# Will this change to a Trainium2 kernel pass its check?

The kernel runs 3 model parts in a row (commandr, nemotron, minicpmd) on the 8 cores of one Trainium2 chip. It is written with Tile and Bass and kept as a source tree under src/, which a build step joins into one file. The check builds it, runs it in the instruction-level simulator with the race detector on, and compares the outputs with a reference. The source before the change passes.

## The change

~~~diff
--- a/src/commandr/attention.py
+++ b/src/commandr/attention.py
@@ -13,7 +13,7 @@
         self.s, self.e = {}, {}
     def scores(self, i, heads, n):
         q, keys = self.qkv.qT, (i + 1) * P
-        s = self.k.bank(n, "scores")
+        s = self.k.bank("scores", at=n)
         for x, h in enumerate(heads):
             accumulate(self.k, s[:, x * keys : (x + 1) * keys], [(q[:, h, token_tile(i)], self.qkv.kT[:, :keys])])
         self.s[i, heads[0]] = s[:, : len(heads) * keys].rearrange("p (h k) -> p h k", h=len(heads))
@@ -44,7 +44,7 @@
         k, v = self.k, self.qkv.v
         if not hasattr(self, "mix"):
             self.mix = k.tile("mix", [P, HEADS, T])
-        o = k.bank(n, "weigh")
+        o = k.bank("weigh", at=n)
         for i in range(TT):
             accumulate(k, o[:, token_tile(i)], [(v[:, j, :], self.pT[:, h, block_of(i, j), :]) for j in range(i + 1)])
         copy = k.act.copy if h % 2 == 0 else k.dve.tensor_copy
--- a/src/commandr/mlp.py
+++ b/src/commandr/mlp.py
@@ -5,13 +5,11 @@
 class Mlp:
     def __init__(self, k, norm):
         self.k, self.norm, self.acc = k, norm, {}
-    def gate_bank(self, m):
-        return 2 + m % 2
     def project(self, kind, m, c0=0, c1=KC, alloc=True):
         group = group_of(m)
         col, per = (m - GROUPS[group][0]) * P, KC // PARTS[group]
         if alloc and c0 == 0:
-            self.acc[kind, m] = self.k.bank(self.gate_bank(m) if kind == "g" else 7, kind)
+            self.acc[kind, m] = self.k.bank(kind, i=m)
         return accumulate(
             self.k, self.acc[kind, m][:, :T],
             [(self.k.w[kind, group, c // per][:, c % per, col : col + P], self.norm.hT[c // 8][:, c % 8, :])
@@ -30,8 +28,8 @@
         self.k.dve.tensor_tensor(hid_out, self.s_s[:], u[:], op=ALU.mult)
     def hidden(self, m, hid_out, scale=False):
         k, group, norm = self.k, group_of(m), self.norm
-        gate = self.acc["g", m] = k.bank(self.gate_bank(m), "g")
-        up = self.acc["u", m] = k.bank(6 + (m + 1) % 2, "u")
+        gate = self.acc["g", m] = k.bank("g", i=m)
+        up = self.acc["u", m] = k.bank("u", i=m)
         g_s, s_s, u_s = (self.scratch(name) for name in ("g_s", "s_s", "u_s"))
         w = {kind: [k.w[kind, group, part][:] for part in range(PARTS[group])] for kind in "gu"}
         hT = [t[:] for t in norm.hT]
--- a/src/commandr/norm.py
+++ b/src/commandr/norm.py
@@ -24,14 +24,14 @@
         self.g_rows = k.tile("g_rows", [KG, D // KG])
         k.stream.rows(k.act, self.g_rows[:], k.ins["g_a"][:].rearrange("(b f) -> b f", b=KG))
     def spread_gain(self, n):
-        self.g_turned = self.k.bank(n, "gain", (P, 8, KG), BF16)
+        self.g_turned = self.k.bank("gain", (P, 8, KG), BF16, at=n)
         columns_of_rows(self.k, self.g_turned, self.g_rows, 8)
     def keep_gain(self):
         turned = self.g_turned[:].rearrange("p c b -> p b c")
         self.k.act.copy(self.g_f[:], turned)
         self.k.dve.tensor_copy(self.g[:], turned.unsqueeze(3).to_broadcast([P, KG, 8, RUN]))
     def warm_up(self, n, count, on=None):
-        keep_warm(self.k, count, self.k.bank(n, "warm")[:], on=None if on is None else on[:, :512])
+        keep_warm(self.k, count, self.k.bank("warm", at=n)[:], on=None if on is None else on[:, :512])
     def total(self, i, dve, act):
         k, xt = self.k, self.k.x[i]
         xc = self.xc[i] = k.tile(f"xc{i % 2}", [P, D])
@@ -54,7 +54,7 @@
     def centred(self, i):
         return self.xc[i][:].rearrange("t (b p c) -> t b c p", b=KG, c=8)
     def turn(self, i, b, n):
-        tp = self.tp[i, b] = self.k.bank(n, "xT", (P, 8, P), BF16)
+        tp = self.tp[i, b] = self.k.bank("xT", (P, 8, P), BF16, at=n)
         turn(self.k, [(tp[:, j, :], self.centred(i)[:, b, j, :]) for j in range(8)])
     def turn_dve(self, i, b):
         xT, xv = self.k.tile("xT", [P, 8, P]), self.centred(i)
@@ -81,7 +81,7 @@
     def split(self):
         self.spread.split(self.rstd[:])
     def broadcast(self, n):
-        bc = self.k.bank(n, "rstd_bc")
+        bc = self.k.bank("rstd_bc", at=n)
         self.spread.spread(bc[:, :T])
         self.k.dve.tensor_copy(self.rstd_bc[:], bc[:, :T])
     def take_power(self):
--- a/src/commandr/output.py
+++ b/src/commandr/output.py
@@ -12,8 +12,8 @@
         self.k, self.wino = k, wino
         self.all, self.sent = {}, {}
     def open(self):
-        self.wino.open_banks(OWN, ((0, 1), (4, 5)))
-        self.acc = self.k.bank(3, "mix2")
+        self.wino.open_banks(OWN)
+        self.acc = self.k.bank("mix2")
     def pairs(self, h, i, cols=slice(0, NO), cores=range(N_CORES)):
         return [(self.all[h][:, r, token_tile(i)], self.k.wo[h][:, r, cols]) for r in cores]
     def readers(self, h, instructions):
@@ -39,7 +39,6 @@
     def keep(self):
         self.x_mix = self.k.tile("x_mix", [P, NO], F32)
         self.k.dve.tensor_tensor(self.x_mix[:], self.acc[:], self.k.xres["xres2"][:, 0, :], op=ALU.add)
-LAST_BANKS = {2: (2, 3), 3: (6, 7), 4: (0, 1), 5: (2, 4)}
 class Down:
     def __init__(self, k, wino, mix):
         self.k, self.wino, self.mix = k, wino, mix
@@ -57,7 +56,7 @@
         return [self.wino.banks[g, i][:] for i in range(2)]
     def first_tiles_theirs(self, ready, behind):
         k, wino = self.k, self.wino
-        wino.open_banks(PARTNER, ((2, 3), (6, 7)))
+        wino.open_banks(PARTNER)
         self.common = k.tile("common_sums", [P, 3, HALF_N], F32)
         self.rest = k.tile("rest", [P, 2, 2, HALF_N], F32)
         sent = [k.tile(f"sent{g}", [P, 2, 2, HALF_N]) for g in PARTNER]
@@ -115,7 +114,7 @@
         return [(self.hid_all[m][:, r, token_tile(2)], self.k.wd[m][:, r, cols]) for m in range(FC) for r in range(DIE)]
     def last_tile_theirs(self, n):
         k, (_, first, width) = self.k, PIECES[n]
-        acc = k.bank(LAST_BANKS[n][0], f"theirs{n}")
+        acc = k.bank("theirs", i=n)
         sent, out = k.tile(f"sent{n}", [P, 1, width]), acc[:, :width]
         pairs = self.last_tile(slice(first, first + width))
         sum_and_store(k, f"their_piece{n}", [(pairs, out, lambda: k.dve.tensor_copy(sent[:, 0], out))], [acc],
@@ -124,7 +123,7 @@
     def finish(self, n, got):
         k, (_, first, width) = self.k, PIECES[n]
         rest = self.mix.x_mix[:, first : first + width]
-        acc = k.bank(LAST_BANKS[n][1], f"piece{n}")
+        acc = k.bank("piece", i=n)
         own, out = k.tile(f"fin_own{n}", [P, 1, width]), acc[:, :width]
         pairs = self.last_tile(slice(NO + first, NO + first + width))
         sum_and_store(
--- a/src/commandr/pair.py
+++ b/src/commandr/pair.py
@@ -2,7 +2,6 @@
 from src.common.base import ACT, ALU, F32, P
 from src.commandr.config import T
 HALF_T = T // 2
-PAIR_BANKS = {"g": (0, 1, 3, 4), "u": (5, 6, 2, 7)}
 PAIR_PLACES = {1: (0, 0), 6: (0, 1), 2: (1, 0), 3: (1, 1), 5: (2, 0), 4: (2, 1), 7: (3, 0)}
 class Pair:
     def __init__(self, k, norm):
@@ -29,7 +28,7 @@
         seven.form(self.k, "T", [self.weights(kind)])
     def half(self, kind, out=None):
         k, rstd = self.k, self.norm.rstd_bc
-        banks = [k.bank(b, f"pair_{kind}") for b in PAIR_BANKS[kind]]
+        banks = k.space.all_banks(f"pair_{kind}")
         product = lambda n: banks[PAIR_PLACES[n][0]][:, HALF_T * PAIR_PLACES[n][1] : HALF_T * (PAIR_PLACES[n][1] + 1)]
         scratch = k.tile("pair_scratch", [P, 4, HALF_T], F32)
         value = k.tile(f"pair_{kind}", [P, 2, 2, HALF_T], F32)
--- a/src/commandr/plan.py
+++ b/src/commandr/plan.py
@@ -1,4 +1,4 @@
-from src.common.arena import SMALL_END, family, in_kb
+from src.common.arena import SMALL_END, Plan, family, in_kb
 from src.common.base import KB
 _SMALL = 198.5
 _PLACES = {
@@ -28,4 +28,11 @@
            | family("fin", 0, 0, 38, 40.25, 42.5, 44.5) | family("fin_own", 28, 29, 182.5, 182.78125, 183.0625, 183.3125))
 PLACES = in_kb(_PLACES | _PIECES)
 SMALL = (int(_SMALL * KB) + 768, SMALL_END)
+BANKS = {
+    "q": (0, 2, 4), "kv": (1, 3, 5),
+    "g": (2, 3), "u": (7, 6), "pair_g": (0, 1, 3, 4), "pair_u": (5, 6, 2, 7),
+    "products0": (2, 3), "products1": (6, 7), "products2": (0, 1), "products3": (4, 5), "mix2": (3,),
+    "theirs": (0, 2, 2, 6), "piece": (1, 4, 3, 7),
+}
+PLAN = Plan(PLACES, SMALL, BANKS)
 
--- a/src/commandr/products.py
+++ b/src/commandr/products.py
@@ -1,7 +1,6 @@
 from src.common import seven
 from src.common.base import N_CORES, P
 from src.commandr.config import FC, NO, token_tile
-GROUPS_N = 4
 GROUP_N = NO // 2
 HALF_N = GROUP_N // 2
 PARTNER, OWN = (0, 1), (2, 3)
@@ -11,10 +10,9 @@
 class Products:
     def __init__(self, k):
         self.k, self.s, self.t, self.banks = k, {}, {}, {}
-    def open_banks(self, groups, numbers):
-        for g, pair in zip(groups, numbers):
-            for i in range(2):
-                self.banks[g, i] = self.k.bank(pair[i], f"products{g}")
+    def open_banks(self, groups):
+        for g in groups:
+            self.banks[g, 0], self.banks[g, 1] = self.k.space.all_banks(f"products{g}")
     def product(self, g, n):
         i, k = {2: (0, 0), 3: (0, 1), 1: (0, 2), 6: (0, 3), 4: (1, 0), 5: (1, 2), 7: (1, 3)}[n]
         return self.banks[g, i][:, HALF_N * k : HALF_N * (k + 1)]
--- a/src/commandr/qkv.py
+++ b/src/commandr/qkv.py
@@ -17,14 +17,14 @@
         return self.norm.hT[g][:, c, token_tile(i)]
     def project_kv(self, i, g, k=True, v=True):
         if (i, "kv") not in self.acc:
-            self.acc[i, "kv"] = self.k.bank(2 * i + 1, "kv")
+            self.acc[i, "kv"] = self.k.bank("kv", i=i)
         part = slice(0 if k else 1, 2 if v else 1)
         accumulate(self.k, self.acc[i, "kv"][:, part.start * P : part.stop * P],
                    [(self.activations(i, g, c), self.k.wkv[g][:, part, c, :]) for c in range(8)],
                    first=k and g == 0, last=v and g == KG - 1)
     def project_q(self, i, g, c0=0, c1=8):
         if (i, "q") not in self.acc:
-            self.acc[i, "q"] = self.k.bank(2 * i, "q")
+            self.acc[i, "q"] = self.k.bank("q", i=i)
         accumulate(self.k, self.acc[i, "q"][:],
                    [(self.activations(i, g, c), self.k.wq[g][c // 4][:, c % 4, :]) for c in range(c0, c1)],
                    first=g + c0 == 0, last=g == KG - 1 and c1 == 8)
@@ -55,7 +55,7 @@
             k.dve.tensor_tensor(rot[:, h0 : h0 + n, :], a[:, :n].rearrange("p h i e -> p h (i e)"),
                                 b[:, :n].rearrange("p h i e -> p h (i e)"), op=ALU.add)
     def transpose(self, i, n):
-        tp = self.k.bank(n, "rotT", (P, HEADS + 1, P), BF16)
+        tp = self.k.bank("rotT", (P, HEADS + 1, P), BF16, at=n)
         turn(self.k, [(tp[:, h, :], self.rot[i][:, h, :]) for h in (HEADS, *range(HEADS))])
         self.k.act.copy(self.kT[:, token_tile(i)], tp[:, HEADS, :])
         self.k.dve.tensor_copy(self.qT[:, :, token_tile(i)], tp[:, :HEADS, :])
--- a/src/commandr/schedule.py
+++ b/src/commandr/schedule.py
@@ -8,12 +8,12 @@
 from src.commandr.norm import Norm
 from src.commandr.output import Collect, Down, Mix
 from src.commandr.pair import Pair
-from src.commandr.plan import PLACES, SMALL
+from src.commandr.plan import PLAN
 from src.commandr.products import Products
 from src.commandr.qkv import Qkv
 class Commandr(Layer):
     def __init__(self, program, out):
-        super().__init__(program, "commandr", PLACES, SMALL, out)
+        super().__init__(program, "commandr", PLAN, out)
         self.x, self.w, self.wkv, self.wq, self.wo, self.wd, self.xres = [None] * TT, {}, {}, {}, {}, {}, {}
         self.norm = Norm(self)
         self.qkv = Qkv(self, self.norm)
@@ -54,7 +54,7 @@
         mlp.hidden(2, self.own[0][:], scale=True)
         for h, n in zip(HEAD_LIST, (0, 1, 4, 5)):
             att.weigh(h, n)
-        self.last_ex = Exchange(self, self.gathered([5, 6]), sems=(0, 0), stream="b", count_own=1)
+        self.last_ex = Exchange(self, self.gathered([5, 6]), sems=(0, 0), stream="last hidden", count_own=1)
         for h in HEAD_LIST:
             self.mix.sent[h] = self.ex.gather(2 + h, att.mix[:, h, :])
         self.ex.to_die([2 + HEADS], [self.own[0][:]])
@@ -114,7 +114,7 @@
         down.sums(2)
     def first_tiles_theirs(self):
         self.last_ex.own_sends_out()
-        self.fin = Collect(self, stream="c")
+        self.fin = Collect(self, stream="output")
         for n, sent in enumerate(self.down.first_tiles_theirs(ready=3, behind=(1, 1, 1, 1, 0, 0, 0))):
             self.fin.ex.to_partner(n, sent)
         self.fin.ex.close()
--- a/src/common/arena.py
+++ b/src/common/arena.py
@@ -1,5 +1,6 @@
 from collections import deque
 from math import prod
+from typing import NamedTuple
 from concourse import mybir
 from src.common.base import BF16, F32, KB, P
 SBUF_BYTES = 212736
@@ -17,16 +18,18 @@
     return {f"{name}{n}": at for n, at in enumerate(places)}
 def in_kb(places):
     return {name: int(kb * KB) for name, kb in places.items()}
+class Plan(NamedTuple):
+    places: dict
+    small: tuple
+    banks: dict
 class Arena:
     def __init__(self, ctx, tc):
         self.sbuf = ctx.enter_context(tc.sbuf_pool(name="arena", bufs=1))
         self.psum = ctx.enter_context(tc.psum_pool(name="banks", bufs=1))
-    def space(self, owner, places, small):
-        return Space(self, owner, places, small)
 class Space:
-    def __init__(self, arena, owner, places, small):
-        self.arena, self.owner, self.places = arena, owner, dict(places)
-        self.next, self.end = small
+    def __init__(self, arena, owner, plan):
+        self.arena, self.owner, self.places, self.banks = arena, owner, dict(plan.places), plan.banks
+        self.next, self.end = plan.small
     def tile(self, name, shape, dtype=BF16):
         size = prod(shape[1:]) * mybir.dt.size(dtype)
         if name not in self.places:
@@ -37,11 +40,14 @@
         assert at % ALIGN == 0 and at + size <= SBUF_BYTES, f"{self.owner}: {name} at {at}, {size} bytes"
         key = f"{self.owner}_{name}"
         return self.arena.sbuf.tile(list(shape), dtype, name=key, tag=key, offset=at)
-    def bank(self, n, name, shape=(P, 512), dtype=F32):
+    def bank(self, name, shape=(P, 512), dtype=F32, i=0, at=None):
+        n = self.banks[name][i % len(self.banks[name])] if at is None else at
         key = f"{self.owner}_{name}"
         return self.arena.psum.tile(list(shape), dtype, name=key, tag=f"bank{n}_{key}", offset=n * BANK_BYTES)
-    def turns(self, *banks):
-        return Turns(self, banks)
+    def all_banks(self, name):
+        return [self.bank(name, i=i) for i in range(len(self.banks[name]))]
+    def turns(self, name):
+        return Turns(self, self.banks[name])
 class Turns:
     def __init__(self, space, banks):
         self.space, self.free, self.kept = space, deque(banks), {}
@@ -51,7 +57,7 @@
             self.kept[name] = n
         else:
             self.free.append(n)
-        return self.space.bank(n, name, shape, dtype)
+        return self.space.bank(name, shape, dtype, at=n)
     def drop(self, name):
         self.free.append(self.kept.pop(name))
 
--- a/src/common/constants.py
+++ b/src/common/constants.py
@@ -1,8 +1,8 @@
-from src.common.arena import SBUF_BYTES, SMALL_END
-from src.common.base import ALU, BF16, F32, P
+from src.common.arena import SBUF_BYTES, SMALL_END, Plan, Space
+from src.common.base import ALU, F32, P
 class Constants:
     def __init__(self, arena, nc):
-        space = arena.space("shared", {}, (SMALL_END, SBUF_BYTES))
+        space = Space(arena, "shared", Plan({}, (SMALL_END, SBUF_BYTES), {}))
         self.zero = space.tile("zero", [P, 512])
         nc.vector.memset(self.zero[:], 0.0)
         self.ident = space.tile("ident", [P, P])
--- a/src/common/norms.py
+++ b/src/common/norms.py
@@ -32,16 +32,16 @@
         n = r.shape[0]
         k.pe.matmul(out, lhsT=k.c.ones[0:n, 0 : out.shape[0]], rhs=r, start=i == 0, stop=i == len(rows) - 1,
                     skip_group_check=True)
-def spread_by_diagonals(k, name, values, bank):
+def spread_by_diagonals(k, name, values, i=0):
     rows, n, tiles = values.shape
     columns = n * tiles
     parts = k.tile(f"{name}_parts", [rows, 2, columns])
     split(k.dve, values.rearrange("t s a -> t (s a)"), [parts[:, 0], parts[:, 1]])
     blocks = k.tile(name, [rows, 2, columns, rows])
-    for i in range(2):
-        diagonals(k, blocks[:, i], parts[:, i])
-    out = k.bank(bank, "spread")[:, 0 : columns * rows]
-    spread(k, out, *(blocks[:, i].rearrange("t s i -> t (s i)") for i in range(2)))
+    for part in range(2):
+        diagonals(k, blocks[:, part], parts[:, part])
+    out = k.bank("spread", i=i)[:, 0 : columns * rows]
+    spread(k, out, *(blocks[:, part].rearrange("t s i -> t (s i)") for part in range(2)))
     return out.rearrange("p (s t) -> p s t", s=n)
 class SpreadByRows:
     TERMS = 3
@@ -57,7 +57,7 @@
         split(self.k.pool, values, [self.terms[:, s, :] for s in range(n)], self.k.tile("left", [rows, tiles], F32)[:])
     def rows(self, bank):
         rows, n, tiles = self.shape
-        turned = self.k.bank(bank, "rows", (n * tiles, rows), BF16)
+        turned = self.k.bank("rows", (n * tiles, rows), BF16, at=bank)
         turn(self.k, [(turned[:], self.terms[:].rearrange("p s i -> p (s i)"))])
         self.row_terms = self.k.tile("rows", [n * tiles, tiles, rows])
         for j in range(tiles):
--- a/src/common/program.py
+++ b/src/common/program.py
@@ -1,4 +1,4 @@
-from src.common.arena import Arena
+from src.common.arena import Arena, Space
 from src.common.constants import Constants
 from src.common.matmul import keep_warm
 from src.common.order import Pipeline, Section
@@ -12,13 +12,13 @@
         self.pipe = Pipeline(tc)
         self.ranks = {}
 class Layer:
-    def __init__(self, program, name, places, small, out):
+    def __init__(self, program, name, plan, out):
         self.program, self.name, self.out = program, name, out
         self.tc, self.nc, self.stream, self.c = program.tc, program.nc, program.stream, program.constants
         nc = self.nc
         self.pe, self.dve, self.act, self.pool, self.sp = nc.tensor, nc.vector, nc.scalar, nc.gpsimd, nc.sync
         self.ins = {k[len(name) + 1 :]: v for k, v in program.ins.items() if k.startswith(name + "_")}
-        self.space = program.arena.space(name, places, small)
+        self.space = Space(program.arena, name, plan)
         self.tile, self.bank = self.space.tile, self.space.bank
     def rank(self, engine):
         ranks = self.program.ranks
@@ -30,5 +30,5 @@
     def load(self, name, loads, **policy):
         self.stream.issue(f"{self.name}_{name}", loads, **policy)
     def keep_warm(self, n, bank):
-        keep_warm(self, n, self.bank(bank, "warm")[:])
+        keep_warm(self, n, self.bank("warm", at=bank)[:])
 
--- a/src/minicpmd/plan.py
+++ b/src/minicpmd/plan.py
@@ -1,4 +1,4 @@
-from src.common.arena import SMALL_END, family, in_kb, run
+from src.common.arena import SMALL_END, Plan, family, in_kb, run
 from src.common.base import KB
 _TILE = 3.125
 _KB = {
@@ -27,4 +27,6 @@
     ("row_t", 1344), ("x1_f32", 1280), ("x1_hi", 640), ("x1_lo", 640), ("hid", 1600), ("silu", 800), ("up", 800),
     ("hid_t0", 1600), ("hid_t1", 1600), ("wd_sb", 640), ("y", 640))
 SMALL = (int(198.5 * KB), SMALL_END)
+BANKS = {"tp": (0, 1, 2, 3), "st": (4, 5, 6, 7)}
+PLAN = Plan(PLACES, SMALL, BANKS)
 
--- a/src/minicpmd/schedule.py
+++ b/src/minicpmd/schedule.py
@@ -6,11 +6,11 @@
 from src.minicpmd import ffn, loads, outproj, qproj, tables
 from src.minicpmd.attention import attention
 from src.minicpmd.config import B, BL, CR, E, H, HID_TILES, KT_D, KVC, OC, XD
-from src.minicpmd.plan import PLACES, SMALL
+from src.minicpmd.plan import PLAN
 class Minicpmd(Layer):
     def __init__(self, program, out):
-        super().__init__(program, "minicpmd", PLACES, SMALL, out)
-        self.tp, self.st = self.space.turns(0, 1, 2, 3), self.space.turns(4, 5, 6, 7)
+        super().__init__(program, "minicpmd", PLAN, out)
+        self.tp, self.st = self.space.turns("tp"), self.space.turns("st")
     def open_hand_over(self):
         self.x = self.tile("x", [B + 2, XD])
         return self.x[0:B, :]
--- a/src/nemotron/attention.py
+++ b/src/nemotron/attention.py
@@ -23,7 +23,7 @@
     k.vT = k.tile("vT", [P, T])
     k.uv_v = fix_mean(k, "v", k.vT[:])
 def value_rows(k):
-    pt = k.bank(0, "v", (P, 1024), BF16)
+    pt = k.bank("v_rows", (P, 1024), BF16)
     turn(k, [(pt[0:TT, c * HEAD : (c + 1) * HEAD], k.vT[:, c * TT : (c + 1) * TT]) for c in range(2)])
     k.vr = k.tile("vr", [TT, 2, HEAD])
     for c in range(2):
@@ -42,7 +42,7 @@
         self.k.dve.tensor_tensor(self.qcs[:], self.z[:].unsqueeze(1).to_broadcast([P, 2, T]), self.k.tab[:], op=ALU.mult)
     def mask(self):
         k = self.k
-        self.s = k.bank(5 + self.g, "s")
+        self.s = k.bank("scores", i=self.g)
         mask = k.mask[:].rearrange("t i r -> t (i r)")
         accumulate(k, self.s[0:TT, 0 : 3 * TT], [(k.c.ident[0:TT, 0:TT], mask)], last=False)
     def scores(self):
@@ -66,7 +66,7 @@
         self.pd = self.tile("pd", [TT, 2, TT])
         diagonals(k, self.pd[:], self.rows.inv[:])
     def transpose(self):
-        self.pt = self.k.bank(1 + self.g, "pT")
+        self.pt = self.k.bank("pT", i=self.g)
         for i in range(3):
             sl = slice(i * TT, (i + 1) * TT)
             accumulate(self.k, self.pt[0:TT, sl], [(self.pe[:, sl], self.pd[:, min(i, 1)])], first=i == 0)
@@ -75,7 +75,7 @@
         self.k.act.copy(self.pT[:], self.pt[0:TT, 0 : 3 * TT])
     def values(self):
         k = self.k
-        self.mx = k.bank((4, 0, 1)[self.g], "mx")
+        self.mx = k.bank("mix", i=self.g)
         accumulate(k, self.mx[:, 0:T], [(k.vr[:, 0, :], self.pT[:, 0 : 2 * TT])], last=False)
         accumulate(k, self.mx[:, TT:T], [(k.vr[:, 1, :], self.pT[:, 2 * TT : 3 * TT])], first=False)
     def store(self):
--- a/src/nemotron/ffn.py
+++ b/src/nemotron/ffn.py
@@ -13,7 +13,7 @@
     return [(k.wu[m][c // 2][:, c % 2, u * P : (u + 1) * P], k.x1_all[m][:, c, :]) for c in cores]
 LAST_CORES = 6
 def start_up(k):
-    k.up_bank = [k.bank(i, "up") for i in (2, 3, 4, 0, 1)]
+    k.up_bank = k.space.all_banks("up")
     k.up = [k.up_bank[u // 2][:, 256 * (u % 2) : 256 * (u % 2) + NX] for u in range(NU)]
     for m in range(NM):
         for c in range(N_CORES if m < NM - 1 else LAST_CORES):
@@ -58,19 +58,19 @@
     s, m = divmod(o, NM)
     return k.dve.scalar_tensor_tensor(k.part[i][:, o - PIECES[i][0], :], k.x1T[:, m, tokens_of(i)], k.own[:, s : s + 1],
                                       acc, op0=ALU.mult, op1=ALU.add)
-DOWN_BANKS = (5, 6, 7, 2, 3, 4)
 def first_tiles(k):
-    tiles = range(len(DOWN_BANKS))
-    accs = [k.bank(DOWN_BANKS[o], "dn") for o in tiles]
+    accs = k.space.all_banks("down")
     for u in range(NU):
-        for o in tiles:
-            accumulate(k, accs[o][:, 0:T], down_pairs(k, o, [u]), first=u == 0, last=u == NU - 1)
-    for o in tiles:
-        store_partial(k, 0, o, accs[o][:, 0:T])
+        for o, acc in enumerate(accs):
+            accumulate(k, acc[:, 0:T], down_pairs(k, o, [u]), first=u == 0, last=u == NU - 1)
+    for o, acc in enumerate(accs):
+        store_partial(k, 0, o, acc[:, 0:T])
+    return len(accs)
 def output_tiles(k, i, outputs):
     tokens = tokens_of(i)
-    turns = [(o + 8 * (i == 3)) % len(DOWN_BANKS) for o in outputs]
-    banks = {turn: k.bank(DOWN_BANKS[turn], "dn") for turn in dict.fromkeys(turns)}
+    depth = len(k.space.banks["down"])
+    turns = [(o + 8 * (i == 3)) % depth for o in outputs]
+    banks = {turn: k.bank("down", i=turn) for turn in dict.fromkeys(turns)}
     weights = list({id(t): t[:] for o in outputs for t, _ in k.wd[o]}.values())
     def job(o, turn):
         acc = banks[turn][:, 0 : tokens.stop - tokens.start]
@@ -81,7 +81,7 @@
     k.ex.scatter(i, k.part[i][:], "R p S f -> S p R f", counted=True)
 def reduce_partials(k, i):
     n = len(PIECES[i][1])
-    red = k.bank(i % 2, "red")
+    red = k.bank("reduced", i=i)
     for r in range(N_CORES):
         for a in range(n):
             accumulate(k, red[0:TT, a * P : (a + 1) * P], [(k.part_all[i][:, r, a * TT : (a + 1) * TT], k.c.ident[:])],
--- a/src/nemotron/plan.py
+++ b/src/nemotron/plan.py
@@ -1,4 +1,4 @@
-from src.common.arena import SMALL_END, family, in_kb
+from src.common.arena import SMALL_END, Plan, family, in_kb
 from src.common.base import KB
 _KB = {
     "x": 64,
@@ -24,4 +24,11 @@
 }
 PLACES = in_kb(_KB) | {name: _ATTENTION + at for name, at in _OVER_X.items()}
 SMALL = (int(198.5 * KB), SMALL_END)
+BANKS = {
+    "gain": (5,), "tables": (4,), "hT": (5, 6, 7), "spread": (6, 7), "acc": (0, 1, 2, 3), "v": (4,),
+    "v_rows": (0,), "scores": (5, 6, 7), "pT": (1, 2, 3), "mix": (4, 0, 1), "x1": (5, 6, 7), "stats": (5,),
+    "up": (2, 3, 4, 0, 1), "down": (5, 6, 7, 2, 3, 4),
+    "reduced": (0, 1),
+}
+PLAN = Plan(PLACES, SMALL, BANKS)
 
--- a/src/nemotron/qkv.py
+++ b/src/nemotron/qkv.py
@@ -4,7 +4,7 @@
 from src.common.transposes import columns_of_rows, copy_scaled, turn_by_matmul
 from src.nemotron.config import BLOCK, EPS, HEAD, JL, NB, NX, T, TT, sender_of
 def gain_columns(k):
-    pa = k.bank(5, "gain", (P, JL, 16), BF16)
+    pa = k.bank("gain", (P, JL, 16), BF16)
     columns_of_rows(k, pa, k.rows_a, JL)
     k.ga = k.tile("ga", [P, JL, 2 * NB], F32)
     k.dve.tensor_copy(k.ga[:], pa[:, :, 0 : 2 * NB])
@@ -17,7 +17,7 @@
     return k.x[:, a, first : first + BLOCK]
 def half_block(k, i):
     b, half = divmod(i, 2)
-    pt = k.bank(5 + i % 3, "hT")
+    pt = k.bank("hT", i=i)
     for s in range(2):
         for a in range(2):
             o = s * T + a * TT
@@ -40,8 +40,8 @@
     k.dve.tensor_scalar(k.ln[:, 0, :], mv[:, :, 0], -1.0, None, op0=ALU.mult)
     k.dve.tensor_tensor(k.ln[:, 1, :], ve[:], k.ln[:, 2, :], op=ALU.mult)
 def tables(k):
-    a = spread_by_diagonals(k, "ln_d", k.ln[:, 0:2, :], 6)
-    b = spread_by_diagonals(k, "ln_e", k.ln[:, 2:3, :], 7)
+    a = spread_by_diagonals(k, "ln_d", k.ln[:, 0:2, :])
+    b = spread_by_diagonals(k, "ln_e", k.ln[:, 2:3, :], i=1)
     k.nmean, k.std, k.rstd = (k.tile(name, [P, T], F32) for name in ("ln_nmean", "ln_std", "ln_rstd"))
     k.act.copy(k.rstd[:], b[:, 0])
     k.act.copy(k.nmean[:], a[:, 0])
@@ -63,7 +63,7 @@
                    first=b == 0, last=b == NB - 1)
 def norm_and_project(k):
     k.ln_st = k.tile("ln_st", [TT, 2, NB, 6], F32)
-    k.acc = {name: k.bank(i, name) for i, name in enumerate(("k", "q0", "q1", "q2"))}
+    k.acc = dict(zip(("k", "q0", "q1", "q2"), k.space.all_banks("acc")))
     for b in range(NB):
         if b < 3:
             block_stats(k, 2 * b)
@@ -76,7 +76,7 @@
             tables(k)
         qkv_block(k, b)
 def project_v(k):
-    k.acc["v"] = k.bank(4, "v")
+    k.acc["v"] = k.bank("v")
     for b in range(NB):
         qkv_block(k, b, ("v",))
 def take_uv(k, names):
--- a/src/nemotron/schedule.py
+++ b/src/nemotron/schedule.py
@@ -4,11 +4,11 @@
 from src.common.program import Layer
 from src.nemotron import ffn, loads, qkv, tables, wo
 from src.nemotron.attention import attention
-from src.nemotron.config import BLOCK, D, NB, NM, NU, NX, PIECES, QH, T, TT
-from src.nemotron.plan import PLACES, SMALL
+from src.nemotron.config import BLOCK, NB, NM, NU, NX, QH, T, TT
+from src.nemotron.plan import PLAN
 class Nemotron(Layer):
     def __init__(self, program, out):
-        super().__init__(program, "nemotron", PLACES, SMALL, out)
+        super().__init__(program, "nemotron", PLAN, out)
         self.wk, self.wq, self.wu, self.wd = [], [], [], []
     def early_tables(self):
         self.load("gain", loads.gain_rows(self))
@@ -18,7 +18,7 @@
         tables.repeat_rope_rows(self)
     def open_hand_over(self, parts):
         self.x = self.tile("x", [TT, 2, N_CORES * BLOCK])
-        self.ex = Exchange(self, [self.x[:]], stream="d", count_own=1)
+        self.ex = Exchange(self, [self.x[:]], stream="hand-over", count_own=1)
         x = self.x[:].rearrange("t a (r p f) -> t a r p f", r=N_CORES, p=parts)
         return HandOver(self.ex, 0, [x[:, :, :, p, :] for p in range(parts)], T)
     def first_loads(self):
@@ -41,7 +41,7 @@
         self.act.preload_act_table_set(LN_EXP_TABLES)
         tables.own_tokens(self)
         qkv.gain_columns(self)
-        tables.rope_and_gain_tables(self, bank=4)
+        tables.rope_and_gain_tables(self)
         self.mix_all = [self.tile(f"mix_all{g}", [P, N_CORES, T]) for g in range(QH)]
         self.x1_all = [self.tile(f"x1_all{m}", [P, N_CORES, NX]) for m in range(NM)]
         self.st_all = self.tile("st_all", [TT, N_CORES, 4], F32)
@@ -77,8 +77,7 @@
             ffn.finish_up(self, i)
             ffn.relu2(self, i)
     def ffn_down(self):
-        ffn.first_tiles(self)
-        ffn.output_tiles(self, 0, range(len(ffn.DOWN_BANKS), 8))
+        ffn.output_tiles(self, 0, range(ffn.first_tiles(self), 8))
         ffn.exchange_partials(self, 0)
         ffn.output_tiles(self, 1, range(8, 16))
         ffn.exchange_partials(self, 1)
--- a/src/nemotron/tables.py
+++ b/src/nemotron/tables.py
@@ -32,8 +32,8 @@
     k.rope_rep = k.tile("rope_rep", [48, 4, 2, 2, ROT])
     for s in range(2):
         k.pool.tensor_copy(k.rope_rep[:, :, s], k.rope_raw[:, s].unsqueeze(2).to_broadcast([48, 4, 2, ROT]))
-def rope_and_gain_tables(k, bank):
-    pt = k.bank(bank, "tables", (P, 1024), BF16)
+def rope_and_gain_tables(k):
+    pt = k.bank("tables", (P, 1024), BF16)
     turn(k, [(pt[:, 48 * a : 48 * a + 48], k.rope_rep[:, a].rearrange("p s d i -> p (s d i)")) for a in range(4)])
     turn(k, [(pt[:, T : T + 48], k.rows_m[:])])
     cs = k.tile("rope_cs", [P, T], F32)
--- a/src/nemotron/wo.py
+++ b/src/nemotron/wo.py
@@ -6,7 +6,7 @@
 def send_mix(k, g):
     k.ex.gather(g, k.mixT[:, g, :], gate=g == QH - 1)
 def residual(k):
-    k.x1 = [k.bank(5 + m, "x1") for m in range(NM)]
+    k.x1 = k.space.all_banks("x1")
     for m in range(NM):
         for a in range(2):
             turn_by_matmul(k, k.x1[m][:, a * TT : (a + 1) * TT], k.xo[:, a, m * P : (m + 1) * P], first=a == 0, last=False)
@@ -19,7 +19,7 @@
     k.act.copy(k.x1T[:, m, :], k.x1[m][:, 0:T])
     k.act.activation(k.x1sq[:, m, :], k.x1T[:, m, :], ACT.Square)
 def send_stats(k):
-    st, first = k.bank(5, "st"), True
+    st, first = k.bank("stats"), True
     for m in range(NM):
         for a in range(2):
             for s, x in enumerate((k.x1T, k.x1sq)):
@@ -39,5 +39,5 @@
     k.dve.tensor_scalar(ve[:], ve[:], 0.0, EPS, op0=ALU.max, op1=ALU.add)
     root_by_pow(k, val[:, 1, :], ve[:])
     k.bc = k.tile("ln2_bc", [P, 2, T], F32)
-    k.act.copy(k.bc[:], spread_by_diagonals(k, "ln2_d", val[:], 6))
+    k.act.copy(k.bc[:], spread_by_diagonals(k, "ln2_d", val[:]))
 
~~~

## Review

The change renames PSUM bank tiles, moves bank numbers into tables and renames Exchange streams. Which callers of bank, turns, space, spread_by_diagonals and the removed names exist, and do they match the new tables?

~~~text
$ grep -rnE 'bank\(|turns\(|\.space\b|spread_by_diagonals|GROUPS_N|LAST_BANKS|DOWN_BANKS|PAIR_BANKS|open_banks|rope_and_gain_tables' src
src/nemotron/schedule.py:44:        tables.rope_and_gain_tables(self, bank=4)
src/nemotron/schedule.py:81:        ffn.output_tiles(self, 0, range(len(ffn.DOWN_BANKS), 8))
src/nemotron/tables.py:35:def rope_and_gain_tables(k, bank):
src/nemotron/tables.py:36:    pt = k.bank(bank, "tables", (P, 1024), BF16)
src/nemotron/attention.py:26:    pt = k.bank(0, "v", (P, 1024), BF16)
src/nemotron/attention.py:45:        self.s = k.bank(5 + self.g, "s")
src/nemotron/attention.py:69:        self.pt = self.k.bank(1 + self.g, "pT")
src/nemotron/attention.py:78:        self.mx = k.bank((4, 0, 1)[self.g], "mx")
src/nemotron/ffn.py:16:    k.up_bank = [k.bank(i, "up") for i in (2, 3, 4, 0, 1)]
src/nemotron/ffn.py:61:DOWN_BANKS = (5, 6, 7, 2, 3, 4)
src/nemotron/ffn.py:63:    tiles = range(len(DOWN_BANKS))
src/nemotron/ffn.py:64:    accs = [k.bank(DOWN_BANKS[o], "dn") for o in tiles]
src/nemotron/ffn.py:72:    turns = [(o + 8 * (i == 3)) % len(DOWN_BANKS) for o in outputs]
src/nemotron/ffn.py:73:    banks = {turn: k.bank(DOWN_BANKS[turn], "dn") for turn in dict.fromkeys(turns)}
src/nemotron/ffn.py:84:    red = k.bank(i % 2, "red")
src/nemotron/wo.py:3:from src.common.norms import root_by_pow, spread_by_diagonals
src/nemotron/wo.py:9:    k.x1 = [k.bank(5 + m, "x1") for m in range(NM)]
src/nemotron/wo.py:22:    st, first = k.bank(5, "st"), True
src/nemotron/wo.py:42:    k.act.copy(k.bc[:], spread_by_diagonals(k, "ln2_d", val[:], 6))
src/nemotron/qkv.py:3:from src.common.norms import root_by_pow, spread_by_diagonals
src/nemotron/qkv.py:7:    pa = k.bank(5, "gain", (P, JL, 16), BF16)
src/nemotron/qkv.py:20:    pt = k.bank(5 + i % 3, "hT")
src/nemotron/qkv.py:43:    a = spread_by_diagonals(k, "ln_d", k.ln[:, 0:2, :], 6)
src/nemotron/qkv.py:44:    b = spread_by_diagonals(k, "ln_e", k.ln[:, 2:3, :], 7)
src/nemotron/qkv.py:66:    k.acc = {name: k.bank(i, name) for i, name in enumerate(("k", "q0", "q1", "q2"))}
src/nemotron/qkv.py:79:    k.acc["v"] = k.bank(4, "v")
src/commandr/products.py:4:GROUPS_N = 4
src/commandr/products.py:14:    def open_banks(self, groups, numbers):
src/commandr/products.py:17:                self.banks[g, i] = self.k.bank(pair[i], f"products{g}")
src/commandr/norm.py:27:        self.g_turned = self.k.bank(n, "gain", (P, 8, KG), BF16)
src/commandr/norm.py:34:        keep_warm(self.k, count, self.k.bank(n, "warm")[:], on=None if on is None else on[:, :512])
src/commandr/norm.py:57:        tp = self.tp[i, b] = self.k.bank(n, "xT", (P, 8, P), BF16)
src/commandr/norm.py:84:        bc = self.k.bank(n, "rstd_bc")
src/commandr/output.py:15:        self.wino.open_banks(OWN, ((0, 1), (4, 5)))
src/commandr/output.py:16:        self.acc = self.k.bank(3, "mix2")
src/commandr/output.py:42:LAST_BANKS = {2: (2, 3), 3: (6, 7), 4: (0, 1), 5: (2, 4)}
src/commandr/output.py:60:        wino.open_banks(PARTNER, ((2, 3), (6, 7)))
src/commandr/output.py:118:        acc = k.bank(LAST_BANKS[n][0], f"theirs{n}")
src/commandr/output.py:127:        acc = k.bank(LAST_BANKS[n][1], f"piece{n}")
src/commandr/mlp.py:8:    def gate_bank(self, m):
(62 lines in all)
~~~

The forty lines show nemotron, products and output numbers that agree with the new BANKS rows so far; the remaining twenty-two lines were cut off. Where is the stream argument of Exchange used, and where does each renamed letter b, c or d stand?

~~~text
$ grep -rnE 'stream=|stream\b.*\[|streams|sems\b|project\(|\.hidden\(|"[abcd]"' src
src/nemotron/schedule.py:21:        self.ex = Exchange(self, [self.x[:]], stream="d", count_own=1)
src/nemotron/schedule.py:50:        qkv.norm_and_project(self)
src/nemotron/tables.py:16:        k.stream.rows(k.pool, k.rope_raw[:, s], k.ins[name][:, :].rearrange("(p a) i -> p a i", a=4))
src/nemotron/tables.py:19:        k.stream.rows(k.pool, k.rows_m[24 * s : 24 * s + 24, :], k.ins[name][:].rearrange("(r p) -> r p", p=P))
src/nemotron/tables.py:24:    k.stream.rows(k.pool, k.own[:], table[bass.ds(k.rank(k.pool), 1), :, :].rearrange("o p s -> (o p) s"))
src/nemotron/attention.py:37:    def project(self):
src/nemotron/attention.py:94:    h[0].project()
src/nemotron/attention.py:99:    h[1].project()
src/nemotron/attention.py:105:    h[2].project()
src/nemotron/qkv.py:64:def norm_and_project(k):
src/schedule.py:24:    n.hidden()
src/commandr/norm.py:25:        k.stream.rows(k.act, self.g_rows[:], k.ins["g_a"][:].rearrange("(b f) -> b f", b=KG))
src/commandr/output.py:144:        sems = [0, 1, 2, 3, 4, 4, *range(5, 5 + len(pieces))]
src/commandr/output.py:145:        self.ex = Exchange(k, [t[:] for t in self.got] + self.home.dests(), sems=sems, stream=stream, count_own=2)
src/commandr/schedule.py:33:        self.load("hidden_BC", [x for group in "BC" for kind in "gu" for x in loads.hidden(self, kind, group)])
src/commandr/schedule.py:34:        mlp.project("g", 0, 0, 20)
src/commandr/schedule.py:37:        mlp.project("g", 0, 20, 28)
src/commandr/schedule.py:43:        mlp.project("g", 0, 28, 32)
src/commandr/schedule.py:46:        mlp.project("u", 0)
src/commandr/schedule.py:52:        self.ex.to_die([1], [self.hidden(1)])
src/commandr/schedule.py:54:        mlp.hidden(2, self.own[0][:], scale=True)
src/commandr/schedule.py:57:        self.last_ex = Exchange(self, self.gathered([5, 6]), sems=(0, 0), stream="b", count_own=1)
src/commandr/schedule.py:67:        self.ex = Exchange(self, dests, sems=(0, 1, 2, 3, 4, 5, 6, 6, 6), count_own=1)
src/commandr/schedule.py:76:        self.mlp.hidden(m, self.own[m][:])
src/commandr/schedule.py:81:        self.ex.to_die([HEADS + 3], [self.hidden(3)])
src/commandr/schedule.py:83:        self.ex.to_die([HEADS + 4], [self.hidden(4)])
src/commandr/schedule.py:117:        self.fin = Collect(self, stream="c")
src/commandr/mlp.py:10:    def project(self, kind, m, c0=0, c1=KC, alloc=True):
src/commandr/mlp.py:46:                    last = self.project(kind, m, 8 * b, 8 * b + 8, alloc=False)
src/commandr/front.py:13:    c.load("front", front + loads.rope(c) + loads.hidden(c, "g", "A"))
src/commandr/front.py:78:    c.load("up_A", loads.hidden(c, "u", "A"))
src/commandr/front.py:85:    qkv.project(2, 0)
src/commandr/front.py:89:    qkv.project(2, 1)
src/commandr/front.py:107:    qkv.project(2, 3)
src/commandr/loads.py:16:        pairs = [fetch(k, f"wq{g}{half}", src[:, 4 * n : 4 * n + 4, :]) for n, half in enumerate(("", "b"))]
src/commandr/qkv.py:31:    def project(self, i, g):
src/common/order.py:3:        self.sems = [tc.alloc_semaphore(f"pipe_{e}") for e in ("pe", "dve", "act")]
src/common/order.py:18:        self.pe, self.dve, self.act = (Counter(sem, self.done) for sem in k.program.pipe.sems)
src/common/weights.py:8:    k.stream.rows(engine, dst, src[(*rest, bass.ds(at, dst.shape[-1]))])
src/common/exchange.py:8:    def __init__(self, k, dests, sems=None, stream=None, count_own=0):
(48 lines in all)
~~~

The earlier bank list was cut before the rest of commandr, common and minicpmd. Which bank callers stand in src/common?

~~~text
$ grep -rnE 'bank\w*\(|turns\(|\.psum|\.space\(|gate_bank|\.(tp|st)\(' src/common
src/common/arena.py:23:        self.psum = ctx.enter_context(tc.psum_pool(name="banks", bufs=1))
src/common/arena.py:40:    def bank(self, n, name, shape=(P, 512), dtype=F32):
src/common/arena.py:42:        return self.arena.psum.tile(list(shape), dtype, name=key, tag=f"bank{n}_{key}", offset=n * BANK_BYTES)
src/common/arena.py:43:    def turns(self, *banks):
src/common/arena.py:54:        return self.space.bank(n, name, shape, dtype)
src/common/constants.py:5:        space = arena.space("shared", {}, (SMALL_END, SBUF_BYTES))
src/common/program.py:21:        self.space = program.arena.space(name, places, small)
src/common/program.py:33:        keep_warm(self, n, self.bank(bank, "warm")[:])
src/common/norms.py:43:    out = k.bank(bank, "spread")[:, 0 : columns * rows]
src/common/norms.py:60:        turned = self.k.bank(bank, "rows", (n * tiles, rows), BF16)
~~~

Every bank caller in src/common is in the change. The stream letters b and d occur at Exchange calls in the schedule.py files of commandr and nemotron, and c at the Collect call, whose stream argument output.py hands to Exchange. Hazards so far: stream names in exchange.py, tags now shared by theirs2 and theirs5, commandr callers beyond the cut list, and the join in src/build.py. What does Exchange do with stream and semaphores?

~~~text
$ cat -n src/common/exchange.py | sed -n '1,80p'
1	from contextlib import ExitStack
2	from concourse import bass
3	from src.common.base import ALL, DIE, ET, N_CORES
4	from src.common.order import await_tiles, drop_wait
5	from src.common.routes import ENGINES, core_of, engines_between, engines_to, rank_of
6	OWN_SEND_COUNTED = "the arrivals count this core's own send"
7	class Exchange:
8	    def __init__(self, k, dests, sems=None, stream=None, count_own=0):
9	        self.k, self.tc, self.dests = k, k.tc, list(dests)
10	        self.sems = list(sems) if sems else list(range(len(self.dests)))
11	        self.left = {s: [n for n, t in enumerate(self.sems) if t == s] for s in self.sems}
12	        self.total = dict.fromkeys(self.left, 0)
13	        self.stack = ExitStack()
14	        self.cc = self.stack.enter_context(self.tc.collective(
15	            replica_groups=ALL, shared_outs=self.dests, sems=len(self.left) + count_own, stream=stream))
16	        self.own, self.own_home = (self.cc.sems[-count_own], self.cc.sems[-1]) if count_own else (None, None)
17	        self.sources, self.own_total, self.homeward = [], 0, []
18	    def close(self):
19	        self.stack.close()
20	    def sem(self, n):
21	        return self.cc.sems[self.sems[n]]
22	    def arrive(self, n, increment, more=False):
23	        s = self.sems[n]
24	        self.total[s] += increment
25	        if more:
26	            return
27	        self.left[s].remove(n)
28	        if not self.left[s]:
29	            dests = [self.dests[j] for j, t in enumerate(self.sems) if t == s]
30	            self.cc.wait_inc(self.sem(n), self.total[s], acquire=dests)
31	    def gather(self, n, mine, pattern="R p f -> S p R f", **how):
32	        return self._broadcast(n, mine, repeat=pattern, **how)
33	    def scatter(self, n, mine, pattern, **how):
34	        return self._broadcast(n, mine, rearrange=pattern, **how)
35	    def _broadcast(self, n, mine, into=None, counted=False, gate=False, more=False, sizes=None, **pattern):
36	        into = self.dests[n] if into is None else into
37	        own = {"local_sem": self.own} if counted else {}
38	        inc = self.cc.remote_dma_broadcast_einops(into, mine, remote_sem=self.sem(n), sizes=sizes, **pattern, **own)
39	        send = self.cc.last_trigger
40	        if counted:
41	            self.sent([mine], self.k.nc.gpsimd.remote_dma_broadcast_local_sem_inc)
42	        if gate:
43	            self.k.stream.open_gate()
44	        self.arrive(n, inc, more)
45	        return send
46	    def sent(self, sources, increment):
47	        self.sources += sources
48	        self.own_total += increment
49	    def own_sends_out(self):
50	        if self.own_total:
51	            self.cc.wait_inc(self.own, self.own_total, acquire_for_writing=self.sources, block_collective=True)
52	        self.sources, self.own_total = [], 0
53	    def reads_arrivals(self, readers, send):
54	        drop_wait(self.k, readers, send, OWN_SEND_COUNTED)
55	    def to_die(self, ns, blocks, behind=()):
56	        self.own_sends_out()
57	        if behind:
58	            await_tiles(self.k.pool, *behind)
59	        for arm in self.tc.SwitchCoreId([ET.Pool]):
60	            rank = rank_of(arm)
61	            pieces = []
62	            for other in range(DIE):
63	                _, to = core_of(arm, rank - rank % DIE + other)
64	                for n, mine in zip(ns, blocks):
65	                    there = bass.Dst(self.dests[n][:, rank % DIE, :], rid=to.rid, pnc=to.pnc, write_sem=self.sem(n).sem)
66	                    pieces.append(([mine], [there]))
67	            self.cc.remote_dma_fused([bass.RemoteDMATransfer(dma_engine_mask=ENGINES, pieces=pieces)], local_sem=self.own)
68	        self.sent(list(blocks), ENGINES.bit_count())
69	        for n in ns:
70	            self.arrive(n, DIE * ENGINES.bit_count() if n == ns[-1] else 0)
71	    def to_one(self, arm, dest, mine, n, rank, counter):
72	        phys, address = core_of(arm, rank)
73	        mask = engines_to(arm, phys)
74	        self.cc.remote_dma(dest, mine, remote_sem=self.sem(n), pid=address.pnc, routing_id=address.rid,
75	                           dma_engine_mask=mask, local_sem=counter)
76	        return mask.bit_count()
77	    def to_partner(self, n, mine):
78	        increments = set()
79	        for arm in self.tc.SwitchCoreId([ET.Pool]):
80	            increments.add(self.to_one(arm, self.dests[n], mine, n, (rank_of(arm) + DIE) % N_CORES, self.own))
~~~

How does Down name the accumulators theirs2 to theirs5 and piece2 to piece5?

~~~text
$ cat -n src/commandr/output.py | sed -n '88,165p'
88	        return [t[:].rearrange("p i j n -> p i (j n)") for t in sent]
89	    def first_tiles_ours(self, got):
90	        k, wino, xres = self.k, self.wino, self.k.xres["xres01"]
91	        base = k.tile("base", [P, 2, 2, GROUP_N], F32)
92	        own = [k.tile(f"fin_own{n}", [P, 2, 2, HALF_N]) for n in range(2)]
93	        for n in range(len(OWN)):
94	            x = xres[:, :2, GROUP_N * n : GROUP_N * (n + 1)]
95	            k.dve.tensor_tensor(base[:, n], x, got[n][:], op=ALU.add)
96	        with k.section("ours") as s:
97	            for n, g in enumerate(OWN):
98	                for m in range(FC):
99	                    last = self.products(m, g)
100	                    if n:
101	                        s.pe.add(last)
102	                        s.pe.frees(*wino.used("hid", [m]))
103	                if not n:
104	                    s.pe.add(last)
105	            s.pe.frees(*self.operands())
106	            for n, g in enumerate(OWN):
107	                for e in (k.act, k.dve):
108	                    s.pe.hold(e, s.pe.n if n else 1)
109	                b = base[:, n].rearrange("p i (j n) -> p i j n", j=2)
110	                self.recombine(s, g, halves(own[n][:]), halves(b))
111	                s.dve.frees(own[n][:], *self.banks(g))
112	            s.dve.frees(self.common[:], self.rest[:], base[:])
113	        return [t[:].rearrange("p i j n -> p i (j n)") for t in own]
114	    def last_tile(self, cols):
115	        return [(self.hid_all[m][:, r, token_tile(2)], self.k.wd[m][:, r, cols]) for m in range(FC) for r in range(DIE)]
116	    def last_tile_theirs(self, n):
117	        k, (_, first, width) = self.k, PIECES[n]
118	        acc = k.bank(LAST_BANKS[n][0], f"theirs{n}")
119	        sent, out = k.tile(f"sent{n}", [P, 1, width]), acc[:, :width]
120	        pairs = self.last_tile(slice(first, first + width))
121	        sum_and_store(k, f"their_piece{n}", [(pairs, out, lambda: k.dve.tensor_copy(sent[:, 0], out))], [acc],
122	                      self.operands(), [sent[:]])
123	        return sent[:]
124	    def finish(self, n, got):
125	        k, (_, first, width) = self.k, PIECES[n]
126	        rest = self.mix.x_mix[:, first : first + width]
127	        acc = k.bank(LAST_BANKS[n][1], f"piece{n}")
128	        own, out = k.tile(f"fin_own{n}", [P, 1, width]), acc[:, :width]
129	        pairs = self.last_tile(slice(NO + first, NO + first + width))
130	        sum_and_store(
131	            k, f"piece{n}", [(pairs, out, lambda: k.dve.tensor_tensor(own[:, 0], out, rest, op=ALU.add))], [acc],
132	            self.operands(), [own[:], self.mix.x_mix[:], got[:]],
133	            before=lambda: k.dve.tensor_tensor(rest, rest, got[:, 0], op=ALU.add))
134	        return own[:]
135	class Collect:
136	    def __init__(self, k, stream):
137	        self.got = [k.tile(f"got{n}", [P, tiles, width]) for n, (tiles, _, width) in enumerate(PIECES)]
138	        out, pieces = k.out[:, :].rearrange("(i t) (c n) -> i t c n", t=P, n=NO), []
139	        for n, (tiles, c0, width) in enumerate(PIECES):
140	            landing = k.nc.dram_tensor(f"{k.name}_landing{n}", [N_CORES, P, tiles, width], self.got[n].dtype) if tiles == 2 else (
141	                k.tile(f"fin{n}", [P, N_CORES, width]))
142	            pieces.append((landing, [out[i][:, :, c0 : c0 + width] for i in ((0, 1) if tiles == 2 else (2,))]))
143	        self.home = Home(pieces, block_of=lambda rank: 2 * (rank % DIE) + rank // DIE)
144	        sems = [0, 1, 2, 3, 4, 4, *range(5, 5 + len(pieces))]
145	        self.ex = Exchange(k, [t[:] for t in self.got] + self.home.dests(), sems=sems, stream=stream, count_own=2)
146	        self.home.open(self.ex, len(self.got))
147	    def collect(self, ns, blocks):
148	        self.home.send(ns, blocks, last=ns[-1] == len(PIECES) - 1)
~~~

In which order does the commandr schedule call these banks and exchanges?

~~~text
$ cat -n src/commandr/schedule.py | sed -n '14,93p'
14	class Commandr(Layer):
15	    def __init__(self, program, out):
16	        super().__init__(program, "commandr", PLACES, SMALL, out)
17	        self.x, self.w, self.wkv, self.wq, self.wo, self.wd, self.xres = [None] * TT, {}, {}, {}, {}, {}, {}
18	        self.norm = Norm(self)
19	        self.qkv = Qkv(self, self.norm)
20	        self.att = Attention(self, self.qkv)
21	        self.mlp, self.pair = Mlp(self, self.norm), Pair(self, self.norm)
22	        wino = Products(self)
23	        self.mix = Mix(self, wino)
24	        self.down = Down(self, wino, self.mix)
25	        self.own = {m: self.tile(f"own{m}", [P, T]) for m in range(1)}
26	    def front(self):
27	        front.first_loads(self)
28	        front.first_token_tiles(self)
29	        front.third_token_tile(self)
30	        front.queries_keys_values(self)
31	    def last_query_tile(self):
32	        qkv, att, mlp = self.qkv, self.att, self.mlp
33	        self.load("hidden_BC", [x for group in "BC" for kind in "gu" for x in loads.hidden(self, kind, group)])
34	        mlp.project("g", 0, 0, 20)
35	        qkv.transpose(2, 6)
36	        att.turn(0, range(4))
37	        mlp.project("g", 0, 20, 28)
38	        for h, n in zip(HEAD_LIST, (4, 5, 6, 0)):
39	            att.scores(2, [h], n)
40	        for h in HEAD_LIST:
41	            att.maxima(2, [h])
42	            att.exponentials(2, [h])
43	        mlp.project("g", 0, 28, 32)
44	        mlp.scale_gate(0)
45	        mlp.silu(0)
46	        mlp.project("u", 0)
47	        att.normalise(2, HEAD_LIST)
48	        self.open_first_exchange()
49	        mlp.up(0, self.own[0][:])
50	        self.ex.to_die([0], [self.own[0][:]])
51	        att.turn(1, range(4))
52	        self.ex.to_die([1], [self.hidden(1)])
53	        self.ex.close()
54	        mlp.hidden(2, self.own[0][:], scale=True)
55	        for h, n in zip(HEAD_LIST, (0, 1, 4, 5)):
56	            att.weigh(h, n)
57	        self.last_ex = Exchange(self, self.gathered([5, 6]), sems=(0, 0), stream="b", count_own=1)
58	        for h in HEAD_LIST:
59	            self.mix.sent[h] = self.ex.gather(2 + h, att.mix[:, h, :])
60	        self.ex.to_die([2 + HEADS], [self.own[0][:]])
61	    def open_first_exchange(self):
62	        mix = self.mix.all
63	        for h in HEAD_LIST:
64	            mix[h] = self.tile(f"mix_all{h}", [P, N_CORES, T])
65	        hid = self.gathered(range(5))
66	        dests = hid[:2] + [mix[h][:] for h in HEAD_LIST] + hid[2:]
67	        self.ex = Exchange(self, dests, sems=(0, 1, 2, 3, 4, 5, 6, 6, 6), count_own=1)
68	    def gathered(self, chunks):
69	        hid = self.down.hid_all
70	        for m in chunks:
71	            hid[m] = self.tile(f"hid{m}", [P, DIE, T])
72	        return [hid[m][:] for m in chunks]
73	    def hidden(self, m):
74	        if m == 1 or m in GROUPS["B"]:
75	            self.own[m] = self.tile(f"own{m}", [P, T])
76	        self.mlp.hidden(m, self.own[m][:])
77	        return self.own[m][:]
78	    def rest_of_hidden(self):
79	        pair = self.pair
80	        pair.act_sums()
81	        self.ex.to_die([HEADS + 3], [self.hidden(3)])
82	        pair.weight_sums("g")
83	        self.ex.to_die([HEADS + 4], [self.hidden(4)])
84	        loads.residual(self, self.act, [2])
85	        self.load("w_o", [x for h in HEAD_LIST for x in loads.w_o(self, h)])
86	        self.rank(self.sp)
87	        pair.weight_sums("u")
88	        pair.half("g")
89	        self.load("w_down01", loads.w_down(self, 0) + loads.w_down(self, 1))
90	        self.mix.open()
91	        self.mix.sums(2, "T")
92	        own = self.tile("own56", [P, 2, T])
93	        pair.half("u", own[:])
~~~

The call at exchange.py lines 14 and 15 passes stream straight to tc.collective, with count_own semaphores taken from its end. Last_tile_theirs names its bank theirs with n, and theirs2 and theirs5 would share one tag. Where does the library read the stream argument of a collective?

~~~text
$ grep -rnE stream lib/concourse
(library or docs, not printed)
~~~

The output.py lines do not show how a pool treats a repeated tag with a fixed offset. Which lines of lib/concourse/tile.py decide the slot, release and wait of a tile with tag and offset given?

~~~text
$ grep -rnE 'offset=|offset:|\btag\b.*(slot|same|ring|rotat|shape|name)|same tag' lib/concourse/tile.py
(nothing)
~~~

The rest of the commandr call sites was cut from the first list. Which commandr bank and tag call sites stand in front.py, pair.py, mlp.py, qkv.py and attention.py, and who calls last_tile_theirs and finish?

~~~text
$ grep -rnE 'bank\(|bank=|last_tile_theirs|finish\(|PIECES|keep_warm|from src.common.arena|BF16.*import|turns\(|\.(tp|st)\(' src/commandr
src/commandr/products.py:17:                self.banks[g, i] = self.k.bank(pair[i], f"products{g}")
src/commandr/norm.py:4:from src.common.matmul import keep_warm
src/commandr/norm.py:27:        self.g_turned = self.k.bank(n, "gain", (P, 8, KG), BF16)
src/commandr/norm.py:34:        keep_warm(self.k, count, self.k.bank(n, "warm")[:], on=None if on is None else on[:, :512])
src/commandr/norm.py:57:        tp = self.tp[i, b] = self.k.bank(n, "xT", (P, 8, P), BF16)
src/commandr/norm.py:84:        bc = self.k.bank(n, "rstd_bc")
src/commandr/config.py:21:PIECES = ((2, 0, 256), (2, 256, 256), (1, 0, 144), (1, 144, 144), (1, 288, 128), (1, 416, 96))
src/commandr/output.py:6:from src.commandr.config import FC, HEADS, NO, PIECES, PLAIN, token_tile
src/commandr/output.py:16:        self.acc = self.k.bank(3, "mix2")
src/commandr/output.py:116:    def last_tile_theirs(self, n):
src/commandr/output.py:117:        k, (_, first, width) = self.k, PIECES[n]
src/commandr/output.py:118:        acc = k.bank(LAST_BANKS[n][0], f"theirs{n}")
src/commandr/output.py:124:    def finish(self, n, got):
src/commandr/output.py:125:        k, (_, first, width) = self.k, PIECES[n]
src/commandr/output.py:127:        acc = k.bank(LAST_BANKS[n][1], f"piece{n}")
src/commandr/output.py:137:        self.got = [k.tile(f"got{n}", [P, tiles, width]) for n, (tiles, _, width) in enumerate(PIECES)]
src/commandr/output.py:139:        for n, (tiles, c0, width) in enumerate(PIECES):
src/commandr/output.py:148:        self.home.send(ns, blocks, last=ns[-1] == len(PIECES) - 1)
src/commandr/schedule.py:123:    def last_tile_theirs(self, *ns):
src/commandr/schedule.py:125:            self.fin.ex.to_partner(n, self.down.last_tile_theirs(n))
src/commandr/schedule.py:129:        fin.collect([2], [down.finish(2, fin.got[2])])
src/commandr/schedule.py:130:        fin.collect([3], [down.finish(3, fin.got[3])])
src/commandr/schedule.py:131:        fin.collect([4, 5], [down.finish(n, fin.got[n]) for n in (4, 5)])
src/commandr/mlp.py:8:    def gate_bank(self, m):
src/commandr/mlp.py:14:            self.acc[kind, m] = self.k.bank(self.gate_bank(m) if kind == "g" else 7, kind)
src/commandr/mlp.py:33:        gate = self.acc["g", m] = k.bank(self.gate_bank(m), "g")
src/commandr/mlp.py:34:        up = self.acc["u", m] = k.bank(6 + (m + 1) % 2, "u")
src/commandr/plan.py:1:from src.common.arena import SMALL_END, family, in_kb
src/commandr/plan.py:27:_PIECES = (family("sent", 191.5, 192.5, 32, 32.28125, 32.5625, 32.8125) | family("got", 139, 140, 141, 141.28125, 141.5625, 141.8125)
src/commandr/plan.py:29:PLACES = in_kb(_PLACES | _PIECES)
src/commandr/attention.py:16:        s = self.k.bank(n, "scores")
src/commandr/attention.py:47:        o = k.bank(n, "weigh")
src/commandr/qkv.py:20:            self.acc[i, "kv"] = self.k.bank(2 * i + 1, "kv")
src/commandr/qkv.py:27:            self.acc[i, "q"] = self.k.bank(2 * i, "q")
src/commandr/qkv.py:58:        tp = self.k.bank(n, "rotT", (P, HEADS + 1, P), BF16)
src/commandr/pair.py:32:        banks = [k.bank(b, f"pair_{kind}") for b in PAIR_BANKS[kind]]
~~~

The stream grep in lib pointed to bass.py lines 1300, 1456 and 1724, which speak of barrier semaphores keyed by replica groups and stream, and to line 1460, a comment on collective tokens; the offset search in tile.py found nothing. In commandr every listed bank caller is changed. Do docs say more about a stream's name, or about a repeated tag?

~~~text
$ grep -rnE 'stream=|named stream|streams? (name|of a collective)|tag=|same tag|tags? |offset=' docs
(library or docs, not printed)
~~~

Line 48 of 02-tile.md says offset tiles may overlap and Tile adds the waits; line 34 says that a tag defaults to the variable name, so that loop tiles share it. No hit showed a meaning of a stream's name. Which other Exchange or collective call, renamed name or BANKS-like global stands in src?

~~~text
$ grep -rnE 'Exchange\(|collective\(|^from src.*plan|^(NM|NU|QH|TT|GROUPS|FC|PARTS|TERMS)\b.*=|^[A-Z, ]*\b(NM|QH|NU)\b[A-Z, ]*=|^class Plan|\bgate_bank|^BANKS|self\.banks|last_tile_theirs\(|exec\(|ast\.|rename' src
src/nemotron/config.py:4:TT = 96
src/nemotron/config.py:8:QH = 3
src/nemotron/config.py:15:NM = DC // P
src/nemotron/config.py:16:NU = FFC // P
src/nemotron/schedule.py:8:from src.nemotron.plan import PLACES, SMALL
src/nemotron/schedule.py:21:        self.ex = Exchange(self, [self.x[:]], stream="d", count_own=1)
src/nemotron/schedule.py:49:        self.ex = Exchange(self, [t[:] for t in (*self.mix_all, *self.x1_all, self.st_all)])
src/nemotron/ffn.py:47:    k.ex = Exchange(k, [*dests, x_next[:]], count_own=2)
src/schedule.py:12:    c.last_tile_theirs(2, 3)
src/schedule.py:15:    c.last_tile_theirs(4, 5)
src/commandr/products.py:13:        self.k, self.s, self.t, self.banks = k, {}, {}, {}
src/commandr/products.py:17:                self.banks[g, i] = self.k.bank(pair[i], f"products{g}")
src/commandr/products.py:20:        return self.banks[g, i][:, HALF_N * k : HALF_N * (k + 1)]
src/commandr/products.py:22:        return self.banks[g, i][:, :GROUP_N]
src/commandr/products.py:24:        return self.banks[g, 1][:, HALF_N : 2 * HALF_N]
src/commandr/config.py:4:TT = T // P
src/commandr/config.py:14:FC = FF // P
src/commandr/config.py:19:GROUPS = {"A": (0, 1, 2), "B": (3, 4), "C": (5, 6)}
src/commandr/config.py:20:PARTS = {"A": 4, "B": 2, "C": 2}
src/commandr/output.py:81:                       *(t for g in OWN for t in self.banks(g)))
src/commandr/output.py:86:                s.dve.frees(sent[g][:], *self.banks(g))
src/commandr/output.py:111:                s.dve.frees(own[n][:], *self.banks(g))
src/commandr/output.py:116:    def last_tile_theirs(self, n):
src/commandr/output.py:145:        self.ex = Exchange(k, [t[:] for t in self.got] + self.home.dests(), sems=sems, stream=stream, count_own=2)
src/commandr/schedule.py:11:from src.commandr.plan import PLACES, SMALL
src/commandr/schedule.py:57:        self.last_ex = Exchange(self, self.gathered([5, 6]), sems=(0, 0), stream="b", count_own=1)
src/commandr/schedule.py:67:        self.ex = Exchange(self, dests, sems=(0, 1, 2, 3, 4, 5, 6, 6, 6), count_own=1)
src/commandr/schedule.py:123:    def last_tile_theirs(self, *ns):
src/commandr/schedule.py:125:            self.fin.ex.to_partner(n, self.down.last_tile_theirs(n))
src/commandr/mlp.py:8:    def gate_bank(self, m):
src/commandr/mlp.py:14:            self.acc[kind, m] = self.k.bank(self.gate_bank(m) if kind == "g" else 7, kind)
src/commandr/mlp.py:33:        gate = self.acc["g", m] = k.bank(self.gate_bank(m), "g")
src/common/exchange.py:14:        self.cc = self.stack.enter_context(self.tc.collective(
src/minicpmd/config.py:21:FC = F // N_CORES
src/minicpmd/schedule.py:9:from src.minicpmd.plan import PLACES, SMALL
src/minicpmd/schedule.py:33:        self.ex = Exchange(self, [t[:] for t in dests])
src/build.py:15:FUNCS = (ast.FunctionDef, ast.AsyncFunctionDef, ast.Lambda)
src/build.py:16:COMPS = (ast.ListComp, ast.SetComp, ast.DictComp, ast.GeneratorExp)
src/build.py:28:        if isinstance(n, (ast.FunctionDef, ast.AsyncFunctionDef, ast.ClassDef)):
src/build.py:30:        elif isinstance(n, (ast.Import, ast.ImportFrom)):
(63 lines in all)
~~~

The hits show QH as 3, four Exchange calls without stream=, and piece calls 2,3 before 4,5 in src/schedule.py; the BANKS-like names that build.py joins were not shown, and the listing was cut after forty of its 63 lines. What does Tile do when one slot, by tag or by overlap, gets a second tile such as theirs5 after theirs2?

~~~text
$ cat -n docs/trainium-docs/programming-models/02-tile.md | sed -n '26,66p'
(library or docs, not printed)
~~~

Lines 33 and 48 answer the slot question: tiles of one tag share its bufs slots (one here, arena.py has bufs=1), and a tile placed with an offset starts its first write after the last use of every tile that was written on those bytes before it, so theirs5 likely waits for theirs2. Open are the name joining in src/build.py, unread, and the stream key in bass.py, seen in hits. Does the changed kernel pass the check?

## Verdict

1. The change moves PSUM bank numbers into BANKS tables, shares some tile names and renames three Exchange streams.
2. Banks: theirs was 2, 6, 0, 2 for pieces 2 to 5 (output.py line 42); (0, 2, 2, 6) indexed by n modulo 4 gives the same. piece was 3, 7, 1, 4, and (1, 4, 3, 7) gives the same. g, u, q, kv, products, pair, scores, pT, mix, hT, spread, up, down and reduced also keep their numbers. mlp.project("u", 0) at schedule.py line 46 still gets bank 7. No new pair of live tiles shares a bank through a number.
3. theirs2 and theirs5 had different tags on bank 2 and now share one. src/schedule.py lines 12 and 15 call pieces 2, 3 before 4, 5. By 02-tile.md lines 33 and 48, tiles of one tag share its slots, and a tile placed with an offset starts its first write after the last use of every tile that was written on those bytes before it. sum_and_store was not read, so this is closed by the page alone.
4. Streams: the call at exchange.py lines 14 and 15 hands the name to tc.collective. The bass.py hits at lines 1300 and 1456 describe a key of groups and stream. The letters b, c, d become three distinct names, likely with equal semaphores and order. The code behind the key was not read, so this stays open, weighed low.
5. Open too: how src/build.py joins BANKS, PLAN and Plan, and whether D or BF16 is still needed where its import went. PLACES already exists in several plans, so the join likely copes.
6. The open name risks weigh most; likely none fires.

Forecast: passes.

## The check

~~~text
tile_stack_commandr_nemotron_minicpmd.py: 49 modules, 2789 lines
Relative error of output 0 in the simulator: 5.560e-03
Relative error of output 1 in the simulator: 8.346e-03
Relative error of output 2 in the simulator: 8.626e-03
1 passed
~~~

## What the pass rests on

The changed kernel passes, as the verdict expected, and the pass closes the open name and stream points only by result. Does the kernel run under manual_schedule?

~~~text
$ grep -rnE 'manual_schedule|engine_order|in_order|priority|no_reorder' src
src/main.py:16:        ctx.enter_context(tc.manual_schedule())
~~~

Docs SKILL.md line 167 named manual_schedule. What do the docs say about the order it keeps on an engine and about a tile that waits for a slot used later?

~~~text
$ grep -rnE 'manual_schedule|Deadlock detected|deadlocked waiting for tile slot' docs/trainium-docs/programming-models/02-tile.md
(library or docs, not printed)
~~~

Where in ffn.py do the six down accumulators of first_tiles interleave on the PE, and which store reads each?

~~~text
$ cat -n src/nemotron/ffn.py | sed -n '40,84p'
40	    shape = [(len(a) * TT, len(a)) for _, a in PIECES]
41	    k.part = [k.tile(f"part{i}", [P, N_CORES, n]) for i, (n, _) in enumerate(shape)]
42	    k.part_all = [k.mix_all[0][:], k.mix_all[1][:], *(k.mix_all[2][:, :, i * TT : (i + 1) * TT] for i in range(2))]
43	    k.fin = [k.tile(f"fin{i}", [TT, n, P]) for i, (_, n) in enumerate(shape)]
44	    rows = lambda i, a: k.out[a * TT : (a + 1) * TT, PIECES[i][0] * P : (PIECES[i][0] + N_CORES) * P].rearrange("t (c n) -> t c n", n=P)
45	    k.home = Home([(k.tile(f"fin_all{n}", [TT, N_CORES, P]), [rows(*block)]) for n, block in enumerate(BLOCKS)])
46	    dests = [*k.part_all, *k.home.dests()]
47	    k.ex = Exchange(k, [*dests, x_next[:]], count_own=2)
48	    k.home.open(k.ex, len(PIECES))
49	    tokens = x_next.shape[0]
50	    parts = x_next.rearrange("t (p r f) -> t p r f", r=N_CORES, f=P)
51	    k.hand_over = HandOver(k.ex, len(dests), [parts[:, p : p + 1] for p in range(parts.shape[1])], tokens)
52	def down_pairs(k, o, us, tokens=slice(0, T)):
53	    return [(k.wd[o][u // 3][0][:, u % 3, k.wd[o][u // 3][1]], k.hid[:, u, tokens]) for u in us]
54	def tokens_of(i):
55	    _, tiles = PIECES[i]
56	    return slice(tiles[0] * TT, (tiles[-1] + 1) * TT)
57	def store_partial(k, i, o, acc):
58	    s, m = divmod(o, NM)
59	    return k.dve.scalar_tensor_tensor(k.part[i][:, o - PIECES[i][0], :], k.x1T[:, m, tokens_of(i)], k.own[:, s : s + 1],
60	                                      acc, op0=ALU.mult, op1=ALU.add)
61	def first_tiles(k):
62	    accs = k.space.all_banks("down")
63	    for u in range(NU):
64	        for o, acc in enumerate(accs):
65	            accumulate(k, acc[:, 0:T], down_pairs(k, o, [u]), first=u == 0, last=u == NU - 1)
66	    for o, acc in enumerate(accs):
67	        store_partial(k, 0, o, acc[:, 0:T])
68	    return len(accs)
69	def output_tiles(k, i, outputs):
70	    tokens = tokens_of(i)
71	    depth = len(k.space.banks["down"])
72	    turns = [(o + 8 * (i == 3)) % depth for o in outputs]
73	    banks = {turn: k.bank("down", i=turn) for turn in dict.fromkeys(turns)}
74	    weights = list({id(t): t[:] for o in outputs for t, _ in k.wd[o]}.values())
75	    def job(o, turn):
76	        acc = banks[turn][:, 0 : tokens.stop - tokens.start]
77	        return down_pairs(k, o, range(NU), tokens), acc, lambda: store_partial(k, i, o, acc)
78	    sum_and_store(k, f"w_down{i}", [job(*x) for x in zip(outputs, turns)], list(banks.values()),
79	                  [*weights, k.hid[:]], [k.part[i][:], k.x1T[:], k.own[:]])
80	def exchange_partials(k, i):
81	    k.ex.scatter(i, k.part[i][:], "R p S f -> S p R f", counted=True)
82	def reduce_partials(k, i):
83	    n = len(PIECES[i][1])
84	    red = k.bank("reduced", i=i)
~~~

By 02-tile.md line 184, a manual_schedule region without engines=, as at src/main.py line 16, has every engine issue its instructions in written order. By line 206, the compile ends in a deadlock message when, inside such a region, an instruction waits for a pool slot and nothing but an instruction written further on, on the same engine, would free it. In ffn.py lines 63 to 67 six down tiles interleave on u before any store. What does the check report when two entries of the BANKS row for down name one bank?

The BANKS row for down in src/nemotron/plan.py names six distinct banks, and first_tiles in src/nemotron/ffn.py opens one accumulator for each entry and interleaves them over u. With the last entry 5, accumulators 0 and 5 share bank 5 and one tag. The first matmul into accumulator 5 must wait for the DVE store of accumulator 0, whose later matmuls stand behind it in the manually ordered PE queue. That closes a cycle, so the build should refuse it.

~~~diff
--- a/src/nemotron/plan.py
+++ b/src/nemotron/plan.py
@@ -27,7 +27,7 @@
 BANKS = {
     "gain": (5,), "tables": (4,), "hT": (5, 6, 7), "spread": (6, 7), "acc": (0, 1, 2, 3), "v": (4,),
     "v_rows": (0,), "scores": (5, 6, 7), "pT": (1, 2, 3), "mix": (4, 0, 1), "x1": (5, 6, 7), "stats": (5,),
-    "up": (2, 3, 4, 0, 1), "down": (5, 6, 7, 2, 3, 4),
+    "up": (2, 3, 4, 0, 1), "down": (5, 6, 7, 2, 3, 5),
     "reduced": (0, 1),
 }
 PLAN = Plan(PLACES, SMALL, BANKS)
~~~

A deadlock from Tile's scheduler at the build is likely, waiting for the slot of nemotron_down in bank 5, before any core runs; no race and no wrong value should be reported.

~~~text
tile_stack_commandr_nemotron_minicpmd.py: 49 modules, 2789 lines
E   concourse.bass_interp.DeadlockException: Deadlock detected!
E   Tile nemotron_down_17205 (needed by I-17211, InstMatmult from src/common/matmul.py:4) is waiting for a slot of tag 'bank5_nemotron_down' of pool 'banks' (bufs=1); all of that tag's slots are held by nemotron_down_17200.
E   If the tiles on a line above must be live at the same time, raise bufs= for their tag or give some of them another tag.
E   If tiles on the same bytes must be live at the same time, give one of them other bytes, for example with offset= or a larger ring window.
Core 0 deadlocked waiting for tile slot nemotron_down_17205 (space=PSUM, bytes=262144, tag=Some("bank5_nemotron_down_banks_98")) in I-17211
(cores stuck: [0]; every core's waits and its program are in check.log)
1 failed
~~~

## Why

The changed kernel passed. For the banks in output.py line 42 and the old DOWN_BANKS, the new rows give the same numbers: theirs 2, 6, 0, 2 for pieces 2 to 5, and down 5, 6, 7, 2, 3, 4. In src/nemotron/ffn.py, first_tiles opens all six down accumulators and interleaves their matmuls over u before any store_partial. With the last down entry set to 5, Tile's scheduler stopped the build: a matmul into one nemotron_down tile waited for the slot of tag bank5_nemotron_down, held by another nemotron_down tile. The runs do not isolate the shared theirs tag, the renamed streams or the other rows. In these runs, six accumulators interleaved before their stores held with six distinct banks, and failed at the build when two of them shared bank 5 and its tag.

Read before the verdict: src/common/exchange.py:1-80, src/commandr/output.py:88-165, src/commandr/schedule.py:14-93, docs/trainium-docs/programming-models/02-tile.md:26-66.
